# Will this change to a Trainium2 kernel pass its check?

The kernel runs 3 model parts in a row (falcon, hunyuan, whisper) on the 8 cores of one Trainium2 chip. It is written with Tile and Bass and kept as a source tree under src/, which a build step joins into one file. The check builds it, runs it in the instruction-level simulator with the race detector on, and compares the outputs with a reference. The source before the change passes.

## The change

~~~diff
--- a/src/common/exchange.py
+++ b/src/common/exchange.py
@@ -2,7 +2,7 @@
 from contextlib import ExitStack
 from typing import NamedTuple, Sequence
 from src.common.base import CHIP, NC
-from src.common.topology import address_of, arms, mask_of, reaching
+from src.common.topology import NEAR_ENGINES, address_of, arms, mask_of, reaching
 class Block(NamedTuple):
     tiles: list
     slots: int
@@ -89,10 +89,10 @@
         self.arrived(slot, due[0], aps)
     def pair(self, moves, group):
         by_parity = [moves(0), moves(1)]
-        share = 16 // len(by_parity[0])
+        share = len(NEAR_ENGINES) // len(by_parity[0])
         def plan(rank):
             return [
-                Move(range(n * share, (n + 1) * share), [(src, [(rank ^ flip, dst)]) for dst, src in pieces])
+                Move(NEAR_ENGINES[n * share : (n + 1) * share], [(src, [(rank ^ flip, dst)]) for dst, src in pieces])
                 for n, (flip, pieces) in enumerate(by_parity[rank % 2])
             ]
         self.deliver(plan, group, [dst for parity in by_parity for _, pieces in parity for dst, _ in pieces])
--- a/src/common/layout.py
+++ b/src/common/layout.py
@@ -48,7 +48,7 @@
     xot=(4, 5), mxt=(3, 7), acc=(0, 1, 2, 4, 5, 6),
     cacc=(0, 1), cs=(3, 4, 7, 3, 0, 1, 4, 7), css=(2,), ctp=(5,), cpv=(6,), m2t=(2,), coacc=(0, 1, 7),
     mean=(3,), var=(4,), gps=(6,), bps=(5,), xps=(6, 7),
-    up=(0, 1, 2, 3, 4, 5), dn=(6, 7, 6, 0, 1, 2) + (0, 1) * 4 + (0, 1, 3, 0), dsum=(3, 1),
+    up=(0, 1, 2, 3, 4, 5), dn=(6, 7, 6, 0, 1, 2) + (0, 1) * 6,
 )
 WHISPER = dict(
     mem0=R1 + 16896, mem1=R1 + 19456, mem2=R1 + 22016,
--- a/src/hunyuan/ffn.py
+++ b/src/hunyuan/ffn.py
@@ -1,7 +1,7 @@
 from src.common.base import ALU, AXX, BF, ENG, F32, block
 from src.common.evacuate import ACT, copy, gelu
 from src.common.ordering import hold, scoped, under
-from src.common.tensor import accumulate, chain
+from src.common.tensor import accumulate
 from src.common.topology import arms
 from src.hunyuan.config import D, HALF, HT, KT, NT, SL
 def alloc_ffn(k):
@@ -90,19 +90,6 @@
             nc.vector.tensor_tensor(t4[:, 1, :], t4[:, 0, :], k.gsl[:], ALU.mult)
             nc.vector.tensor_tensor(o[:], t4[:, 1, :], k.x2tok[:, tt, :], ALU.add)
         return [under(nc, f"down_finish{tt}", step) for step in (half, total, rows)]
-    def add(self, tt):
-        k, nc = self.k, self.k.nc
-        r = k.recv[tt]
-        hold(nc.sync, r[:])
-        with nc.named_scope(f"down_add{tt}"):
-            ps = k.bank("dsum", [128, SL], F32)
-            chain(nc, ps[:], [(k.ident[:], r[:, core, :]) for core in range(8)])
-        def rows():
-            t, o = k.t4.next(), k.o.next()
-            self.rows[tt] = o
-            nc.vector.tensor_tensor(t[:, 0, :], ps[:], k.gsl[:], ALU.mult)
-            nc.vector.tensor_tensor(o[:], t[:, 0, :], k.x2tok[:, tt, :], ALU.add)
-        return under(nc, f"down_add{tt}", rows)
     def deliver(self, tt):
         k, o = self.k, self.rows[tt]
         with k.nc.named_scope(f"down_deliver{tt}"):
--- a/src/whisper/cross_attn.py
+++ b/src/whisper/cross_attn.py
@@ -157,7 +157,8 @@
     for h in range(2):
         p = slice(64 * h, 64 * h + 64)
         nc.vector.tensor_tensor(out=k.cmix[p, 0:T], in0=k.oT[p, T * h : T * h + T], in1=k.norm[p, 0:T], op=ALU.mult)
-    nc.vector.tensor_tensor(out=k.cmix[64:128, T:], in0=k.oC[64:128, :], in1=k.norm[64:128, T : T + TC], op=ALU.mult)
+    c = slice(64, 128)
+    k.mixed = nc.vector.tensor_tensor(out=k.cmix[c, T:], in0=k.oC[c, :], in1=k.norm[c, T:], op=ALU.mult)
 @scoped
 def gather_cmix(k):
     k.exchange.broadcast(k.CO[:], k.cmix[:], "local", repeat="R p t -> S p R t")
--- a/src/whisper/loads.py
+++ b/src/whisper/loads.py
@@ -61,5 +61,5 @@
 def down_weights(k):
     k.w_down = weight(k, "w_down", D, 1, NM, frame="down")
     loads = k.w_down.loads()
-    return [[load] for load in loads[:3]], [loads[3:]]
+    return [[load] for load in loads[:3]], loads[3:]
 
--- a/src/whisper/plan.py
+++ b/src/whisper/plan.py
@@ -91,43 +91,42 @@
     self_transposes_c(k)
     run("D42")
     self_scores(k, 2)
-    run("k_bias own K00 K01")
+    run("k_bias own")
     self_softmax(k, 2)
+    run("D50")
     self_mix_transpose(k, (2,))
     self_mix(k, (2,))
     gather_mixC(k)
     k.res1 = residual(k, k.xb, 4, 0, "res1")
-    run("K10 K11 K20 K21")
-    run("M0 norms")
-    o_projection(k, lambda: run("T30 T31"), lambda: run("T40 K30"), lambda: run("K31"))
+    run("D51 D52 K00 K01 K10")
+    o_projection(k, lambda: run("K11 K20"), lambda: run("M0 K21"), lambda: run("norms"))
 def to_cross_mix(k, down):
     bg, run = k.bg, k.bg.run
+    down.settle()
     down.send(4)
     bg.loads += up_weights(k)
-    steps = down.steps(2)
-    run("T41")
+    steps = [*down.steps(2), *down.steps(3)]
+    step = lambda: steps.pop(0)()
+    run("T30 T31")
     fold_cq(k)
-    run("M2 K40")
+    run("T40 K30 K31")
+    spread_cq(k)
+    step()
+    run("M2 T41 T50")
     swap_k(k, 0, 4)
-    run("K41")
-    spread_cq(k)
-    steps.pop(0)()
-    run("T50 T51")
-    steps.pop(0)()
-    run("v_bias K50 K51")
-    steps.pop(0)()
+    step()
+    run("T51 K40 K41")
+    step()
+    cross_q(k, lambda: run("K50"))
     down.deliver(2)
-    run("M4")
-    bg.settle()
-    swap_k(k, 4, 6)
-    down.settle()
-    now, k.later = down_weights(k)
-    bg.loads += now
-    cross_q(k, lambda: run("V00"))
-    run("V01 V10")
+    run("K51 M4 v_bias")
     swap_cq(k)
     cross_q_tiles(k)
     bg.settle()
+    swap_k(k, 4, 6)
+    down.send(5)
+    now, k.later = down_weights(k)
+    bg.loads += now
     k.kv = "kv_late"
     k.res2 = residual(k, k.x1f, 5, 2, "res2", more=6)
     def value(f, load=True, swap=1):
@@ -136,12 +135,16 @@
         if swap:
             swap_v(k, f + 1 - swap, f + 1)
     value(0, swap=0)
+    step()
     value(1, swap=2)
+    step()
     value(2)
+    step()
     run("V30")
     cross_scores(k, 0)
     cross_max(k, 0)
     value(3)
+    down.deliver(3)
     cross_qc_tile(k)
     cross_exp(k, 0)
     cross_scores(k, 1)
@@ -149,6 +152,7 @@
     cross_exp(k, 1)
     k.nc.scalar.preload_act_table_set("gelu_apprx_tanh_and_others")
     value(4, load=False)
+    down.settle()
     cross_transpose(k, 0, 0)
     cross_transpose(k, 0, 1)
     cross_norm(k, 0)
@@ -162,32 +166,22 @@
     cross_out(k)
     gather_cmix(k)
 def to_output(k, down):
-    run = k.bg.run
-    k.bg.loads += k.later
-    for step in down.steps(3):
+    k.stream.behind(k.later, k.mixed)
+    for step in (*down.steps(4), *down.steps(5)):
         step()
-    run("D50 D51")
-    k.bg.settle()
-    keep_warm(k, 2, 6)
-    co_projection(k, lambda: keep_warm(k, 2, 3), lambda: keep_warm(k, 1, 3))
+    keep_warm(k, 13, 6)
+    co_projection(k, lambda: keep_warm(k, 3, 3), lambda: keep_warm(k, 2, 3))
     final_residual(k)
-    run("D52")
-    rows = down.add(4)
-    k.bg.settle()
-    rows()
     up_bias(k)
+    keep_warm(k, 6, 6)
     for engine in (k.nc.sync, k.nc.gpsimd):
         hold(engine, k.X2[:])
-    down.send(5)
-    down.deliver(3)
     down.deliver(4)
-    down.store(*range(5))
+    down.deliver(5)
+    down.store(*range(6))
     mlp(k)
     exchange_partials(k)
     settle_exit(k)
-    down.add(5)()
-    down.deliver(5)
-    down.store(5)
     k.exchange.settle("local")
     keep_warm(k, 9, 5)
     reduce_columns(k)
~~~

## Review

The diff moves down.steps, down.send, down.deliver and down.settle calls in src/whisper/plan.py and drops add from src/hunyuan/ffn.py. This look reads ffn.py up to the start of steps. Which tiles, banks and rings do steps, send, deliver and settle use, and how many buffers stand behind each?

~~~text
$ cat -n src/hunyuan/ffn.py | sed -n '1,80p'
1	from src.common.base import ALU, AXX, BF, ENG, F32, block
2	from src.common.evacuate import ACT, copy, gelu
3	from src.common.ordering import hold, scoped, under
4	from src.common.tensor import accumulate, chain
5	from src.common.topology import arms
6	from src.hunyuan.config import D, HALF, HT, KT, NT, SL
7	def alloc_ffn(k):
8	    k.hid = [k.at("hid", [128, 3, HT, 128], BF, plus=4608 * hf) for hf in range(2)]
9	    k.u3 = k.ring("u3", [128, 8, HALF], F32, 3)
10	    k.t4 = k.ring("t4", [128, 4, SL], F32, 2)
11	    k.o = k.ring("o", [128, SL], BF, NT)
12	@scoped
13	def prepare_up(k, k0, k1):
14	    nc = k.nc
15	    if k0 == 0:
16	        k.bps = k.bank("bps", [128, HT, 2], F32)
17	        k.bup = k.keep("bup", [128, HT])
18	    for kt in range(k0, k1):
19	        w, s, last = k.wup.row(kt), k.s3[:, kt, :], kt == KT - 1
20	        accumulate(nc, [(k.bps[:, ht, :], w[:, block(ht)], s, ht == 0 and kt == 0, last) for ht in range(HT)])
21	        nc.vector.tensor_scalar(k.wup.row(kt), k.wup.row(kt), k.modT[:, 2 * KT + kt:2 * KT + kt + 1], None, ALU.mult)
22	    if k1 == KT:
23	        nc.vector.tensor_reduce(k.bup[:], k.bps[:], AXX, ALU.add)
24	        nc.vector.tensor_tensor(k.bup[:], k.bup[:], k.vecT[:, k.vcol["b_up"]:k.vcol["b_up"] + HT], ALU.add)
25	def up_matmul(k, up, hf, ht, kts=None):
26	    k.wup.stationary(k.nc, up[:], lambda kt: k.cAll[hf][:, :, kt, :], block(ht), kts)
27	def up_finish(k, up, hf, ht):
28	    nc = k.nc
29	    u = k.u3.next()
30	    nc.vector.tensor_tensor(u[:], up[:], k.rall[:, :, HALF * hf:HALF * hf + HALF], ALU.mult)
31	    dst = k.hid[hf][:, :, ht, :].rearrange("p i (r j) -> p r i j", r=8)
32	    gelu(nc, dst, u[:].rearrange("p r (i j) -> p r i j", j=16), k.bup[:, ht:ht + 1])
33	@scoped
34	def up_first(k, meanwhile):
35	    ups = [k.bank("up", [128, 8, HALF], F32) for ht in range(HT)]
36	    for kt in range(KT):
37	        for ht in range(HT):
38	            up_matmul(k, ups[ht], 0, ht, [kt])
39	        if kt in meanwhile:
40	            meanwhile[kt]()
41	    for ht in range(HT):
42	        up_finish(k, ups[ht], 0, ht)
43	@scoped
44	def up_second(k, ht):
45	    up = k.bank("up", [128, 8, HALF], F32)
46	    up_matmul(k, up, 1, ht)
47	    up_finish(k, up, 1, ht)
48	class Down:
49	    def __init__(self, k):
50	        self.k, self.parts, self.rows = k, {}, {}
51	        self.ran = lambda last: None
52	        self.units = {f"D{tt}{c}": (lambda tt=tt, c=c: self.chunk(tt, c)) for tt in range(NT) for c in range(3)}
53	    def chunk(self, tt, c):
54	        k, nc = self.k, self.k.nc
55	        if c == 0:
56	            key, plus = (("part", 0), ("part", 2816), ("part", 5632), ("recv", 0), ("recv0", 0), ("recv0", 0))[tt]
57	            self.parts[tt] = k.at(key, [128, D], BF, "part", plus=plus)
58	        part, cols = self.parts[tt], slice(512 * c, min(512 * c + 512, D))
59	        d = k.bank("dn", [128, 512], F32)[:, 0:cols.stop - cols.start]
60	        self.ran(k.wdn.moving(nc, d, lambda ht: k.hid[tt // 3][:, tt % 3, ht, :], cols))
61	        return lambda: copy(nc, ACT, part[:, cols], d)
62	    def send(self, tt):
63	        k, how = self.k, dict(rearrange="R p (S n) -> S p R n", sizes={"n": SL})
64	        with k.nc.named_scope(f"down_send{tt}"):
65	            k.exchange.broadcast(k.recv[tt][:], self.parts[tt][:], "down" if tt else "sent", **how)
66	    def tile(self, tt):
67	        with self.k.nc.named_scope(f"down_tile{tt}"):
68	            for c in range(3):
69	                self.chunk(tt, c)()
70	        self.send(tt)
71	    def finish(self, tt):
72	        for step in self.steps(tt):
73	            step()
74	        self.deliver(tt)
75	    def steps(self, tt):
76	        k, nc = self.k, self.k.nc
77	        r, cell = k.recv[tt], {}
78	        def half():
79	            cell["t4"] = k.t4.next()
80	            nc.vector.tensor_tensor(cell["t4"][:], r[:, 0:4, :], r[:, 4:8, :], ALU.add)
~~~

Lines 53 to 65 of ffn.py place parts 4 and 5 both at key recv0, plus 0, and send(tt) reads parts[tt]; the rest of steps and deliver, after line 80, was not printed. The diff runs D50 to D52 above the send(4) of to_cross_mix. In src/whisper/plan.py, what stands between D42 and that send(4), and which function comes first?

~~~text
$ cat -n src/whisper/plan.py | sed -n '55,125p'
55	    k.lnA, out = feature_columns(k, k.rowsA, "lnA", "lnA", F32)
56	    out()
57	    qkv_bias(k)
58	    hold(k.nc.sync, k.x)
59	    load_rest(k)
60	    more_constants(k)
61	    ln1_normalize(k)
62	    run("D20 D21 D22")
63	    ln1_transpose(k)
64	    out = residual_columns(k)
65	    project_qkv(k, 0)
66	    project_qkv(k, 1)
67	    out()
68	    evacuate_qk(k)
69	    k.bg.settle()
70	    swap_c(k)
71	    down.send(2)
72	    project_qkv(k, 2)
73	    k.bg.loads += late_weights(k)
74	    self_transposes(k)
75	    run("D30")
76	    self_scores(k, 0)
77	    self_scores(k, 1)
78	    evacuate_v(k)
79	    run("D31 D32")
80	    self_softmax(k, 0)
81	    self_softmax(k, 1)
82	    k.bg.settle()
83	    down.send(3)
84	    self_mix_transpose(k, (0, 1))
85	    self_mix(k, (0, 1))
86	    gather_mixO(k)
87	    row_tables(k)
88	    late_constants(k)
89	    down.finish(1)
90	    run("D40 D41")
91	    self_transposes_c(k)
92	    run("D42")
93	    self_scores(k, 2)
94	    run("k_bias own K00 K01")
95	    self_softmax(k, 2)
96	    self_mix_transpose(k, (2,))
97	    self_mix(k, (2,))
98	    gather_mixC(k)
99	    k.res1 = residual(k, k.xb, 4, 0, "res1")
100	    run("K10 K11 K20 K21")
101	    run("M0 norms")
102	    o_projection(k, lambda: run("T30 T31"), lambda: run("T40 K30"), lambda: run("K31"))
103	def to_cross_mix(k, down):
104	    bg, run = k.bg, k.bg.run
105	    down.send(4)
106	    bg.loads += up_weights(k)
107	    steps = down.steps(2)
108	    run("T41")
109	    fold_cq(k)
110	    run("M2 K40")
111	    swap_k(k, 0, 4)
112	    run("K41")
113	    spread_cq(k)
114	    steps.pop(0)()
115	    run("T50 T51")
116	    steps.pop(0)()
117	    run("v_bias K50 K51")
118	    steps.pop(0)()
119	    down.deliver(2)
120	    run("M4")
121	    bg.settle()
122	    swap_k(k, 4, 6)
123	    down.settle()
124	    now, k.later = down_weights(k)
125	    bg.loads += now
~~~

The same lines of ffn.py pass the key recv0, the string "part" and an offset to k.at. Hazards named so far: part 5 may overwrite part 4 before its send, and a dn bank may be shared with a live tile. Where is at defined, and where are the keys recv and recv0 placed or used?

~~~text
$ grep -rnE 'def at\(|def bank\(|def ring\(|def keep\(|recv0|recv=|"recv"|\.recv\b|class (Stream|Background)|def (behind|settle|broadcast|deliver|arrived)\(' src
src/hunyuan/plan.py:54:    k.recv = [k.at("recv0", [128, 8, SL], BF)]
src/hunyuan/plan.py:56:    k.exchange.open(Block([*k.cAll, k.rall, k.x2tok, k.recv[0], k.outg[0]], 8))
src/hunyuan/plan.py:112:    load_between(k.recv[0][:])
src/hunyuan/plan.py:119:    k.recv += [k.at("recv", [128, 8, SL], BF, plus=2816 * i) for i in range(1, NT)]
src/hunyuan/plan.py:121:    return [*k.recv[1:], *k.outg[1:]]
src/hunyuan/ffn.py:56:            key, plus = (("part", 0), ("part", 2816), ("part", 5632), ("recv", 0), ("recv0", 0), ("recv0", 0))[tt]
src/hunyuan/ffn.py:65:            k.exchange.broadcast(k.recv[tt][:], self.parts[tt][:], "down" if tt else "sent", **how)
src/hunyuan/ffn.py:77:        r, cell = k.recv[tt], {}
src/hunyuan/ffn.py:95:        r = k.recv[tt]
src/hunyuan/ffn.py:106:    def deliver(self, tt):
src/hunyuan/ffn.py:113:    def settle(self):
src/common/arena.py:15:    def bank(self, name, shape, dtype, bank):
src/common/arena.py:50:    def at(self, key, shape, dtype, name=None, plus=0):
src/common/arena.py:52:    def keep(self, name, shape, dtype, frame=None):
src/common/arena.py:56:    def ring(self, key, shape, dtype, n=1, frame=None):
src/common/arena.py:62:    def bank(self, key, shape, dtype, at=None, name=None):
src/common/stream.py:10:class Stream:
src/common/stream.py:38:    def behind(self, loads, inst):
src/common/layout.py:17:    w_up2=92 * KB, w_up3=108 * KB, w_down1=124 * KB, w_down2=140 * KB, recv=156 * KB, part=168 * KB,
src/common/layout.py:40:    t4=R4, o=R4 + 5632, xb=R4 + 7168, u3=R4 + 17856, recv0=R1 + 25344, outg0=R1 + 28160, recv=R2, outg=R2 + 16896,
src/common/layout.py:85:               recv=24 * KB, rest=8 * KB)
src/common/layout.py:98:              recv=33792, cAll=16896, rall=3072, x2tok=2112)
src/common/layout.py:100:    down = _of(HUNYUAN, part=8448, w_down=16896, hid=9216, t4=5632, o=2112, recv0=5632, recv=16896, x2tok=2112)
src/common/layout.py:105:    late += _of(HUNYUAN, w_down=16896, t4=7744, recv0=5632)
src/common/exchange.py:52:    def broadcast(self, out, src, group=None, alone=False, **pattern):
src/common/exchange.py:85:    def deliver(self, plan, group, aps):
src/common/exchange.py:104:        def arrived(rank):
src/common/exchange.py:110:    def arrived(self, slot, count, aps):
src/common/exchange.py:112:    def settle(self, name):
src/common/context.py:30:    def keep(self, name, shape, dtype=F32, frame=None):
src/common/context.py:32:    def ring(self, key, shape, dtype, n=1, frame=None):
src/common/planner.py:53:    def settle(self, name, group, sent, us, prio):
src/common/planner.py:117:class Background:
src/common/planner.py:131:    def settle(self):
src/falcon/down.py:51:        return [Move.of(ALL_ENGINES if i == 1 else NEAR_ENGINES, part[:], [(rank ^ i, k.recv[s][:, i - 1, :])])]
src/falcon/down.py:54:    c = k.send(name + ".send", lambda: k.exchange.deliver(plan, "all", [k.recv[s][:, i - 1, :]]), [b], 8, lag)
src/falcon/down.py:55:    add = lambda: nc.vector.tensor_tensor(rest[:], rest[:], k.recv[s][:, i - 1, :], ALU.add)
src/falcon/plan.py:52:    k.recv = [k.at("recv", [P, 3, DC], BF, f"recv{s}", plus=s * 3 * KB) for s in range(NS)]
src/falcon/plan.py:54:    k.exchange.open(Block([*k.recv, *k.outbuf[: NS - 1], *tiles], 3 * NS + NS + len(tiles)))
~~~

Line 56 of ffn.py and line 40 of layout.py put parts 4 and 5 at the same R1 + 25344. In the new order D50 to D52 write part 5 between D42 and the send(4) at line 105 of plan.py, which reads part 4. What does at in src/common/arena.py do with a tile that already lies there: another address, a release, or nothing?

~~~text
$ cat -n src/common/arena.py | sed -n '1,75p'
1	from src.common.base import bytes_of
2	from src.common.layout import END
3	BANK = 2048
4	class Arena:
5	    def __init__(self, tc, stack):
6	        self.sbuf = stack.enter_context(tc.sbuf_pool(name="arena", bufs=1))
7	        self.psum = stack.enter_context(tc.psum_pool(name="banks", bufs=1))
8	        self.serial = 0
9	    def _name(self, name):
10	        self.serial += 1
11	        return f"{name}_{self.serial}"
12	    def tile(self, name, shape, dtype, offset):
13	        assert offset + bytes_of(shape, dtype) <= END, (name, shape, offset)
14	        return self.sbuf.tile(list(shape), dtype, name=self._name(name), offset=offset)
15	    def bank(self, name, shape, dtype, bank):
16	        return self.psum.tile(list(shape), dtype, name=self._name(name), offset=BANK * bank)
17	class Frame:
18	    def __init__(self, arena, spans):
19	        self.arena, self.spans = arena, [list(span) for span in spans]
20	    def take(self, size):
21	        for span in self.spans:
22	            if span[0] + size <= span[1]:
23	                span[0] += size
24	                return span[0] - size
25	        raise MemoryError(f"{size} bytes, left: {self.spans}")
26	    def tile(self, name, shape, dtype):
27	        return self.arena.tile(name, shape, dtype, self.take(bytes_of(shape, dtype)))
28	class Ring:
29	    def __init__(self, arena, name, shape, dtype, offset=0, n=1, banks=None):
30	        self.arena, self.name, self.shape, self.dtype = arena, name, shape, dtype
31	        self.offset, self.banks, self.turn = offset, banks, 0
32	        self.n = n if banks is None else len(banks)
33	    def next(self):
34	        k, self.turn = self.turn % self.n, self.turn + 1
35	        if self.banks is not None:
36	            return self.arena.bank(self.name, self.shape, self.dtype, self.banks[k])
37	        return self.arena.tile(self.name, self.shape, self.dtype, self.offset + k * bytes_of(self.shape, self.dtype))
38	class Turns:
39	    def __init__(self, tiles):
40	        self.tiles, self.turn = tiles, 0
41	    def next(self):
42	        self.turn += 1
43	        return self.tiles[(self.turn - 1) % len(self.tiles)]
44	class Memory:
45	    def __init__(self, arena, places, kept, banks, **frames):
46	        self.arena, self.places, self.banks = arena, places, banks
47	        self.kept = Frame(arena, kept)
48	        self.frames = {name: Frame(arena, spans) for name, spans in frames.items()}
49	        self.taken = dict.fromkeys(banks, 0)
50	    def at(self, key, shape, dtype, name=None, plus=0):
51	        return self.arena.tile(name or key, shape, dtype, self.places[key] + plus)
52	    def keep(self, name, shape, dtype, frame=None):
53	        return self.frame(frame).tile(name, shape, dtype)
54	    def frame(self, name):
55	        return self.kept if name is None else self.frames[name]
56	    def ring(self, key, shape, dtype, n=1, frame=None):
57	        if key in self.banks:
58	            return Ring(self.arena, key, shape, dtype, banks=self.banks[key])
59	        if key in self.places:
60	            return Ring(self.arena, key, shape, dtype, self.places[key], n)
61	        return Ring(self.arena, key, shape, dtype, self.frame(frame).take(n * bytes_of(shape, dtype)), n)
62	    def bank(self, key, shape, dtype, at=None, name=None):
63	        if at is None:
64	            banks = self.banks[key]
65	            at = banks[self.taken[key] % len(banks)]
66	            self.taken[key] += 1
67	        return self.arena.bank(name or key, shape, dtype, at)
~~~

The diff leaves parts 4 and 5 untouched in src/hunyuan/ffn.py. Another caller could change the place or moment of the sends. Where does src/ call send, chunk, the units D40 to D52, parts or Down, and does a wrapper delay a unit's returned copy?

~~~text
$ grep -rnE 'down\.|Down\(|\.parts|\.units|D4[0-9]|D5[0-9]' src
src/hunyuan/plan.py:111:    down.tile(0)
src/hunyuan/plan.py:116:    down.finish(0)
src/hunyuan/attention.py:13:    k.units = [{"id": (hf, h), "neg": k.neg.next()} for hf in range(2) for h in range(2)]
src/hunyuan/attention.py:15:        k.units[2 * hf]["mix"] = k.units[2 * hf + 1]["mix"] = k.mix.next()
src/hunyuan/attention.py:52:    unit = lambda n: k.units[n]
src/hunyuan/ffn.py:50:        self.k, self.parts, self.rows = k, {}, {}
src/hunyuan/ffn.py:52:        self.units = {f"D{tt}{c}": (lambda tt=tt, c=c: self.chunk(tt, c)) for tt in range(NT) for c in range(3)}
src/hunyuan/ffn.py:57:            self.parts[tt] = k.at(key, [128, D], BF, "part", plus=plus)
src/hunyuan/ffn.py:58:        part, cols = self.parts[tt], slice(512 * c, min(512 * c + 512, D))
src/hunyuan/ffn.py:65:            k.exchange.broadcast(k.recv[tt][:], self.parts[tt][:], "down" if tt else "sent", **how)
src/whisper/mlp.py:77:        row, hid = k.w_down.row(m), k.hid[:, m, :]
src/whisper/mlp.py:85:    k.drain.run("down", [k.hid, k.w_down.chunks[-1][0]], last)
src/whisper/plan.py:51:    k.bg.units.update(down.units)
src/whisper/plan.py:52:    down.ran = lambda last: setattr(k, "last", last)
src/whisper/plan.py:54:    down.tile(1)
src/whisper/plan.py:71:    down.send(2)
src/whisper/plan.py:83:    down.send(3)
src/whisper/plan.py:89:    down.finish(1)
src/whisper/plan.py:90:    run("D40 D41")
src/whisper/plan.py:92:    run("D42")
src/whisper/plan.py:105:    down.send(4)
src/whisper/plan.py:107:    steps = down.steps(2)
src/whisper/plan.py:119:    down.deliver(2)
src/whisper/plan.py:123:    down.settle()
src/whisper/plan.py:134:        run(" ".join(unit for unit in ("V%d0" % f, "V%d1" % f) if unit in bg.units), load=load)
src/whisper/plan.py:167:    for step in down.steps(3):
src/whisper/plan.py:169:    run("D50 D51")
src/whisper/plan.py:174:    run("D52")
src/whisper/plan.py:175:    rows = down.add(4)
src/whisper/plan.py:181:    down.send(5)
src/whisper/plan.py:182:    down.deliver(3)
src/whisper/plan.py:183:    down.deliver(4)
src/whisper/plan.py:184:    down.store(*range(5))
src/whisper/plan.py:188:    down.add(5)()
src/whisper/plan.py:189:    down.deliver(5)
src/whisper/plan.py:190:    down.store(5)
src/whisper/loads.py:63:    loads = k.w_down.loads()
src/schedule.py:23:    down = Down(h)
src/common/stream.py:20:        total = [16 * sum(len(load.parts) for load in group) for group in plan]
src/common/stream.py:26:                    for out, src in load.parts:
(48 lines in all)
~~~

The grep placed class Background at line 117 of src/common/planner.py. The order of part 4's copy, part 5's copy and send(4) depends on when run executes a unit and when settle executes the closing step. What do run and settle do with units in this file?

~~~text
$ cat -n src/common/planner.py | sed -n '110,150p'
110	                if not waits[u]:
111	                    del waits[u]
112	                    avail.append(u)
113	        assert not waits, "planner: unreachable ops, such as " + next(iter(waits)).name
114	def in_order(words, jobs):
115	    for word in words.split():
116	        jobs[word[0]](*map(int, word[1:]))
117	class Background:
118	    def __init__(self, stream, units, clash, mark):
119	        self.stream, self.units, self.clash, self.mark = stream, units, clash, mark
120	        self.evacuate, self.pending = None, ""
121	        self.loads = []
122	    def run(self, names, load=True):
123	        for name in names.split():
124	            assert not self.clash(self.pending, name), (self.pending, name)
125	            with self.stream.nc.named_scope("bg_" + name):
126	                after = self.units.pop(name)()
127	            self.settle()
128	            self.evacuate, self.pending = after, name
129	            if self.loads and load:
130	                self.stream.behind(self.loads.pop(0), self.mark())
131	    def settle(self):
132	        if self.evacuate:
133	            self.evacuate()
134	        self.evacuate, self.pending = None, ""
~~~

Memory.at only makes a pool tile at the fixed offset, and Background.run settles D42 before D50's copy, so part 5's tile and write come between part 4's copies and send(4). What do the library's pool and release texts say of an access to a tile after an overlapping tile has been allocated?

~~~text
$ grep -rnE '[Oo]verlap.*(tile|alloc|release)|[Rr]eleased|stale|deadlock|use.after|[Dd]eadlock' docs
(library or docs, not printed)
~~~

Line 14 of arena.py calls sbuf.tile with an explicit offset. Where does lib/ handle an explicit offset, overlapping tiles and an access after release?

~~~text
$ grep -rnE 'offset.*overlap|overlap.*(tile|pool)|[Ss]tale|after release|already released|[Dd]eadlock|uninit' lib/concourse
(library or docs, not printed)
~~~

The grep in docs pointed to docs/trainium-docs/programming-models/02-tile.md, line 48 on tiles placed by hand and line 62 on one of the refusals, but the decisive text was cut short. What happens when an older tile is read after the overlapping newer tile has been written?

~~~text
$ cat -n docs/trainium-docs/programming-models/02-tile.md | sed -n '46,66p'
(library or docs, not printed)
~~~

Line 48 of the Tile page says of tiles placed with an offset that the first write to one waits for the last use of those written before it on the same bytes, so no silent overwrite; D50's copy must wait for send(4), written later. On which engines does broadcast in src/common/exchange.py place the send, and what must precede it there?

~~~text
$ cat -n src/common/exchange.py | sed -n '28,107p'
28	        stack.push(self._leave)
29	    def _leave(self, failed, *_):
30	        if failed is None:
31	            self.close()
32	    def open(self, block):
33	        self.close()
34	        self.block = ExitStack()
35	        opened = self.tc.collective(replica_groups=CHIP, sems=block.slots, shared_outs=[t[:] for t in block.tiles])
36	        self.cc = self.block.enter_context(opened)
37	        self.slots, self.groups = list(self.cc.sems), {}
38	    def close(self):
39	        if self.block is not None:
40	            for name in self.groups:
41	                self.settle(name)
42	            self.block.close()
43	        self.block = None
44	    def slot(self):
45	        return self.slots.pop(0)
46	    def _group(self, name):
47	        if name is None:
48	            return None, {}
49	        if name not in self.groups:
50	            self.groups[name] = Group(self.slot())
51	        return self.groups[name], dict(local_sem=self.groups[name].slot)
52	    def broadcast(self, out, src, group=None, alone=False, **pattern):
53	        slot = self.slot()
54	        group, local = self._group(group)
55	        count = self.cc.remote_dma_broadcast_einops(out, src, remote_sem=slot, **pattern, **local)
56	        for rank in range(NC) if group else ():
57	            group.sent(rank, self.nc.gpsimd.remote_dma_broadcast_local_sem_inc, [src])
58	        self.cc.wait_inc(slot, count, acquire=[out], block_collective=alone)
59	    def send(self, slot, plan, group=None, then=None, engines=()):
60	        group, local = self._group(group)
61	        seen = set()
62	        for arm, rank in arms(self.tc, *engines):
63	            taken, moves, sources = 0, [], []
64	            for lanes, pieces in plan(rank):
65	                mask = mask_of(lanes)
66	                assert not mask & taken, (rank, lanes)
67	                taken |= mask
68	                aimed = []
69	                for src, dsts in pieces:
70	                    to = [(dst, address_of(arm, core, lanes)) for core, dst in dsts]
71	                    aimed.append(([src], [bass.Dst(dst, rid=pa.rid, pnc=pa.pnc, write_sem=slot.sem) for dst, pa in to]))
72	                    sources.append(src)
73	                if len(aimed) == 1:
74	                    moves.append(bass.RemoteDMATransfer(dma_engine_mask=mask, srcs=aimed[0][0], dsts=aimed[0][1]))
75	                else:
76	                    how = dict(pieces=aimed, alu_op=bass.HOSTGEN_ALU_COPY)
77	                    moves.append(bass.RemoteDMATransfer(dma_engine_mask=mask, **how))
78	            if moves:
79	                self.cc.remote_dma_fused(moves, **local)
80	            if rank not in seen and group:
81	                group.sent(rank, bin(taken).count("1"), sources)
82	            seen.add(rank)
83	            if then:
84	                then(rank)
85	    def deliver(self, plan, group, aps):
86	        slot, due = self.slot(), [arrivals(plan, rank) for rank in range(NC)]
87	        assert len(set(due)) == 1, due
88	        self.send(slot, plan, group)
89	        self.arrived(slot, due[0], aps)
90	    def pair(self, moves, group):
91	        by_parity = [moves(0), moves(1)]
92	        share = 16 // len(by_parity[0])
93	        def plan(rank):
94	            return [
95	                Move(range(n * share, (n + 1) * share), [(src, [(rank ^ flip, dst)]) for dst, src in pieces])
96	                for n, (flip, pieces) in enumerate(by_parity[rank % 2])
97	            ]
98	        self.deliver(plan, group, [dst for parity in by_parity for _, pieces in parity for dst, _ in pieces])
99	    def to_rank0(self, place, src, lanes=reaching, group=None, own=False, then=None, engines=()):
100	        slot = self.slot()
101	        senders = range(0 if own else 1, NC)
102	        def plan(rank):
103	            return [Move.of(lanes(rank, 0), src, [(0, place(rank))])] if rank in senders else []
104	        def arrived(rank):
105	            if rank == 0:
106	                self.arrived(slot, arrivals(plan, 0), [place(r) for r in senders])
107	                if then:
~~~

Lines 56 to 57 of exchange.py hand src to group.sent, and the send goes out through the collective; the engine of the broadcast itself was not shown. In the new order settle runs after send(4) and send(5). What do Group.sent and settle hold, and which engine waits on which sources?

~~~text
$ grep -rnE '^class Group|^    def |pending|source|wait|acquire|release|free|critical|self\.(count|due|srcs|aps)|group\.|groups' src/common/exchange.py
13:    def of(lanes, src, to):
18:class Group:
19:    def __init__(self, slot):
20:        self.slot, self.due, self.sources = slot, dict.fromkeys(range(NC), 0), {r: [] for r in range(NC)}
21:    def sent(self, rank, count, aps):
22:        self.due[rank] += count
23:        self.sources[rank] += aps
25:    def __init__(self, tc, stack):
29:    def _leave(self, failed, *_):
32:    def open(self, block):
35:        opened = self.tc.collective(replica_groups=CHIP, sems=block.slots, shared_outs=[t[:] for t in block.tiles])
37:        self.slots, self.groups = list(self.cc.sems), {}
38:    def close(self):
40:            for name in self.groups:
44:    def slot(self):
46:    def _group(self, name):
49:        if name not in self.groups:
50:            self.groups[name] = Group(self.slot())
51:        return self.groups[name], dict(local_sem=self.groups[name].slot)
52:    def broadcast(self, out, src, group=None, alone=False, **pattern):
57:            group.sent(rank, self.nc.gpsimd.remote_dma_broadcast_local_sem_inc, [src])
58:        self.cc.wait_inc(slot, count, acquire=[out], block_collective=alone)
59:    def send(self, slot, plan, group=None, then=None, engines=()):
63:            taken, moves, sources = 0, [], []
72:                    sources.append(src)
81:                group.sent(rank, bin(taken).count("1"), sources)
85:    def deliver(self, plan, group, aps):
90:    def pair(self, moves, group):
99:    def to_rank0(self, place, src, lanes=reaching, group=None, own=False, then=None, engines=()):
110:    def arrived(self, slot, count, aps):
111:        self.cc.wait_inc(slot, count, acquire=aps)
112:    def settle(self, name):
113:        group = self.groups[name]
114:        due, group.due = group.due, dict.fromkeys(range(NC), 0)
117:        sources, group.sources = group.sources, {r: [] for r in range(NC)}
120:            for ap in (ap for r in range(NC) for ap in sources[r]):
127:                self._settled(group, due[rank], sources[rank])
128:    def _settled(self, group, count, aps):
129:        self.cc.wait_inc(group.slot, count, acquire_for_writing=aps, block_collective=True)
~~~

Lines 112 to 129 of exchange.py show that settle takes the group's sources for writing in a wait on the local slot; the engine was not shown. D50's copy needs part 4's last use, and one settle now covers parts 4 and 5. Do lines 112 on join both sources in one wait, or can part 4 be released alone?

~~~text
$ cat -n src/common/exchange.py | sed -n '110,132p'
110	    def arrived(self, slot, count, aps):
111	        self.cc.wait_inc(slot, count, acquire=aps)
112	    def settle(self, name):
113	        group = self.groups[name]
114	        due, group.due = group.due, dict.fromkeys(range(NC), 0)
115	        if not any(due.values()):
116	            return
117	        sources, group.sources = group.sources, {r: [] for r in range(NC)}
118	        if len(set(due.values())) == 1:
119	            every = []
120	            for ap in (ap for r in range(NC) for ap in sources[r]):
121	                if not any(ap is one for one in every):
122	                    every.append(ap)
123	            self._settled(group, due[0], every)
124	            return
125	        for _, rank in arms(self.tc):
126	            if due[rank]:
127	                self._settled(group, due[rank], sources[rank])
128	    def _settled(self, group, count, aps):
129	        self.cc.wait_inc(group.slot, count, acquire_for_writing=aps, block_collective=True)
~~~

Lines 118 to 129 of exchange.py make one wait on every source of the group if the counts are equal, and otherwise one wait per rank on all of that rank's sources; either way parts 4 and 5 would be settled together. Does the check stop on the resulting cycle between part 4's last use and part 5's first write?

## Verdict

1. The change runs D50, D51 and D52 before send(4), sends part 5 before the last settle, and drops add.
2. ffn.py line 56 puts parts 4 and 5 both at recv0, plus 0 (layout.py line 40: R1 + 25344). Memory.at makes no copy and no other address.
3. Before, send(4) at plan.py line 105 and settle at line 123 preceded D50 at line 169, so part 4's last use came before part 5's first write.
4. Now Background.run closes D50's ACT copy into part 5 before send(4), which still reads part 4. By line 48 of the Tile page, the first write to a tile placed with an offset waits for the last use of those written before it on the same bytes. This closes silent overwrite, but turns the order round.
5. The first new settle precedes send(4). The next one follows send(4) and send(5); exchange.py lines 117 to 129 settle their sources together, in one acquire_for_writing wait or in one per rank. Part 4's last use is thus likely this wait, which follows the send of part 5, which needs D50 to D52 written. D50's copy waits for that wait: a cycle. Also send(4) follows copies that stand behind D50's copy on ACT.
6. Still open, not read: the dn banks, loads behind k.mixed, NEAR_ENGINES in pair, the t4 ring across steps, norm's width. They weigh less than the cycle, which the build likely refuses.

Forecast: deadlock.

## The check

~~~text
tile_stack_falcon_hunyuan_whisper.py: 52 modules, 3747 lines
E   concourse.bass_interp.DeadlockException: Deadlock detected!
E   Tile part_826_16448 (needed by I-16484, InstTensorCopy from src/common/evacuate.py:4) is waiting for a slot of tag 'offset=152160 bytes=2816 bufs=1 align_bytes=32' of pool 'arena' (bufs=1); all of that tag's slots are held by part_816_16388.
E   Tile dn_834_16486 (needed by I-16487, InstMatmult from src/common/tensor.py:3) is waiting for a slot of tag 'offset=2048 bytes=2048 bufs=1 align_bytes=32' of pool 'banks' (bufs=1); all of that tag's slots are held by dn_827_16449.
E   If the tiles on a line above must be live at the same time, raise bufs= for their tag or give some of them another tag.
E   If tiles on the same bytes must be live at the same time, give one of them other bytes, for example with offset= or a larger ring window.
Core 0 deadlocked waiting for tile slot part_826_16448 (space=SB, bytes=360448, tag=Some("offset=152160 bytes=2816 bufs=1 align_bytes=32_arena_95")) in I-16484
Core 0 deadlocked waiting for tile slot dn_834_16486 (space=PSUM, bytes=262144, tag=Some("offset=2048 bytes=2048 bufs=1 align_bytes=32_banks_98")) in I-16487
(cores stuck: [0]; every core's waits and its program are in check.log)
1 failed
~~~

## Finding the cause

The build names a part tile at offset 152160, 2816 bytes, waiting for the part tile before it, as parts 4 and 5 at recv0. Other bytes for part 5 would be one cure. Which tiles do Down's deliver, store and settle read, and does outg[0], which line 40 puts at R1 + 28160, stay in use?

~~~text
$ cat -n src/hunyuan/ffn.py | sed -n '70,125p'
70	        self.send(tt)
71	    def finish(self, tt):
72	        for step in self.steps(tt):
73	            step()
74	        self.deliver(tt)
75	    def steps(self, tt):
76	        k, nc = self.k, self.k.nc
77	        r, cell = k.recv[tt], {}
78	        def half():
79	            cell["t4"] = k.t4.next()
80	            nc.vector.tensor_tensor(cell["t4"][:], r[:, 0:4, :], r[:, 4:8, :], ALU.add)
81	            if tt:
82	                hold(nc.sync, r[:])
83	        def total():
84	            t4 = cell["t4"]
85	            nc.vector.tensor_tensor(t4[:, 0:2, :], t4[:, 0:2, :], t4[:, 2:4, :], ALU.add)
86	            nc.vector.tensor_tensor(t4[:, 0, :], t4[:, 0, :], t4[:, 1, :], ALU.add)
87	        def rows():
88	            t4, o = cell["t4"], k.o.next()
89	            self.rows[tt] = o
90	            nc.vector.tensor_tensor(t4[:, 1, :], t4[:, 0, :], k.gsl[:], ALU.mult)
91	            nc.vector.tensor_tensor(o[:], t4[:, 1, :], k.x2tok[:, tt, :], ALU.add)
92	        return [under(nc, f"down_finish{tt}", step) for step in (half, total, rows)]
93	    def deliver(self, tt):
94	        k, o = self.k, self.rows[tt]
95	        with k.nc.named_scope(f"down_deliver{tt}"):
96	            if tt == 0:
97	                k.outg[tt].share(k.exchange, o[:], "sent")
98	            else:
99	                k.outg[tt].to_rank0(k.exchange, o[:], own=True, group="down")
100	    def settle(self):
101	        self.k.exchange.settle("down")
102	    def store(self, *tts):
103	        k = self.k
104	        with k.nc.named_scope("down_store"):
105	            for _, rank in arms(k.tc, ENG.SP):
106	                if rank == 0:
107	                    for tt in tts:
108	                        k.outg[tt].store(k.nc.sync, k.out[block(tt), :])
~~~

Layout.py places outg0 2816 bytes above recv0, and line 100 counts 5632 bytes at recv0, twice one part. Which frames and which tiles occupy recv0, outg0 and part at the time of D50, in lines 25 to 110 of layout.py?

~~~text
$ cat -n src/common/layout.py | sed -n '8,87p'
8	    w_o=32 * KB,
9	    mix_in=48 * KB,
10	    outbuf=32 * KB,
11	    own=76 * KB,
12	    h2=64 * KB,
13	    x2=80 * KB,
14	    mix_src=88 * KB,
15	    x=92 * KB, xn=100 * KB, h=108 * KB, w_qkv=124 * KB, v=148 * KB, ka=153 * KB, qa=161 * KB, pt=169 * KB,
16	    mix=181 * KB, junk=182 * KB,
17	    w_up2=92 * KB, w_up3=108 * KB, w_down1=124 * KB, w_down2=140 * KB, recv=156 * KB, part=168 * KB,
18	    rest=181 * KB,
19	)
20	FALCON_KEPT = [(189 * KB, SHARED[0])]
21	FALCON_BANKS = dict(acc=(0, 1), s0=(2,), s1=(3,), st=(4,), pv=(6, 7))
22	R4 = 0
23	R0 = R4 + 24640
24	R5 = R0 + 32768
25	E1 = R5 + 13824
26	R2 = E1 + 21440
27	R1 = R2 + 34144
28	R3 = R1 + 30976
29	E2 = R3 + 16896
30	E3 = E2 + 23904
31	HUNYUAN = dict(
32	    wmodA=156 * KB, wmodB=167 * KB, cond=180 * KB, silt=180 * KB + 352, sil=180 * KB + 384, part66=180 * KB + 416,
33	    mods=R2, bm01r=R2 + 11264, wqkv=R2 + 16896, bqkvr=R2 + 28512, hrows=R2 + 29920,
34	    bqkv=R2 - 1056, sq=R2 - 1568, ss=R2 - 1184, hT=R2, zn=R2 + 30048, z=R3 + 5632,
35	    w_o=R1, w_cq=R0, w_co=R2, qT=R4, kT=R4 + 3072, V=R4 + 6144, pt=R4 + 8288, mix=R4 + 22112,
36	    memx=R3, wckv=R5 + 8192,
37	    p=R4, cpt=R4 + 4096, mix2=R4 + 7168, mix2T=R4 + 9984, q2=R4 + 12096, x2b=R4 + 13632, csq=R4 + 15744,
38	    qc=R5, cT=R5 + 3072, x2rows=R5 + 5184, rall=R5 + 8000, x2tok=R5 + 11072, cAll=R3,
39	    w_up=R1, part=R1 + 16896, w_down=R0, hid=R0 + 22528,
40	    t4=R4, o=R4 + 5632, xb=R4 + 7168, u3=R4 + 17856, recv0=R1 + 25344, outg0=R1 + 28160, recv=R2, outg=R2 + 16896,
41	)
42	EARLY = [(E1, R2 - 1568), (E2, E3)]
43	HUNYUAN_KEPT = [(E3, SHARED[0])]
44	HUNYUAN_BANKS = dict(
45	    condT=(5,), modps=(6, 7), b01ps=(5,), bqkvps=(6,), turnh=(4,),
46	    tp=(4, 5, 6, 7),
47	    e=(0, 2),
48	    xot=(4, 5), mxt=(3, 7), acc=(0, 1, 2, 4, 5, 6),
49	    cacc=(0, 1), cs=(3, 4, 7, 3, 0, 1, 4, 7), css=(2,), ctp=(5,), cpv=(6,), m2t=(2,), coacc=(0, 1, 7),
50	    mean=(3,), var=(4,), gps=(6,), bps=(5,), xps=(6, 7),
51	    up=(0, 1, 2, 3, 4, 5), dn=(6, 7, 6, 0, 1, 2) + (0, 1) * 6,
52	)
53	WHISPER = dict(
54	    mem0=R1 + 16896, mem1=R1 + 19456, mem2=R1 + 22016,
55	    memT=R1, w_coO=R0 + 22528, w_coC=R0 + 25088,
56	    P0=E1 + 17280, P1=E2,
57	)
58	WHISPER_EARLY = [(E1, R2), (E2, E3), (R4 + 9280, R4 + 17856)]
59	WHISPER_UP = [(E1 + 7680, E1 + 17280), (E2 + 17280, E2 + 19840), (E2 + 3200, E2 + 5760)]
60	WHISPER_DOWN = [(R2, R2 + 7680), (E2 + 5760, E2 + 10880)]
61	WHISPER_BESIDE = [(R3, E2), (R1 + 7680, R1 + 16896), (R5, R5 + 11072), (R4 + 17856, R0), (R0 + 31744, R5),
62	                  (R0 + 16896, R0 + 22528), (R2 + 16896, R2 + 19712)]
63	WHISPER_BEHIND = [(R1 + 16896, R1 + 25344)]
64	WHISPER_TAIL = [(R1, R1 + 7680)]
65	WHISPER_KEPT = WHISPER_BESIDE + WHISPER_BEHIND + WHISPER_TAIL
66	WHISPER_BANKS = dict(
67	    lnA=(5,), hT=(7, 5), b_qkv=(2,), xres=(3,), qk=(6,), v=(7,),
68	    qkT=(5,), qkcT=(7,), s=(6, 5, 7), sPT=(6,), smix=(5,),
69	    ahead=(2, 0, 1), memT=(0, 1), kv=(2, 3, 4), kv_late=(6, 7),
70	    x=(5, 6), gram=(7,),
71	    cqrows=(0,), cqgb=(5,), cq=(7,), cqT=(7,), cqcT=(5,),
72	    cs=(0, 3), PT=(0, 1, 3, 4), norm=(0,), co=(2,), coc=(5,),
73	    upgb=(4,), x2t=(7,), up=(0, 1, 2, 3, 4), dn=(7, 5, 0), ln3=(6,), red=(4,),
74	)
75	def _apart(what, spans):
76	    spans = sorted(spans)
77	    for (_, end), (start, _) in zip(spans, spans[1:]):
78	        assert end <= start, (what, end, start)
79	def _of(places, **sizes):
80	    return [(places[key], places[key] + size) for key, size in sizes.items()]
81	def check():
82	    for kept in (FALCON_KEPT, HUNYUAN_KEPT + EARLY, WHISPER_KEPT + WHISPER_EARLY, WHISPER_UP + WHISPER_DOWN):
83	        _apart("spans of a layer", kept + [SHARED])
84	    down = _of(FALCON, w_up0=32 * KB, outbuf=32 * KB, h2=12 * KB, own=3 * KB, x2=8 * KB, w_down1=32 * KB,
85	               recv=24 * KB, rest=8 * KB)
86	    first = _of(HUNYUAN, bm01r=5632, wqkv=11616, bqkvr=1056, hrows=192, bqkv=1056, sq=384, ss=128)
87	    _apart("hunyuan's first weights beside falcon's down phase", down + FALCON_KEPT + first + _of(HUNYUAN, part66=288, mods=2112))
~~~

Line 56 of src/hunyuan/plan.py opens an exchange block with recv[0] and outg[0], and line 111 runs tile 0. The later life of outg[0] decides whether R1 + 28160 is free. What do lines 50 to 125 do with outg, recv and the block?

~~~text
$ cat -n src/hunyuan/plan.py | sed -n '48,125p'
48	    k.qc = k.at("qc", [E, H, OWN], BF)
49	    k.cT = k.at("cT", [128, 2, KT, HALF], BF)
50	    k.x2rows = k.at("x2rows", [OWN, D], BF)
51	    k.rall = k.at("rall", [128, 8, OWN], F32)
52	    k.x2tok = k.at("x2tok", [128, NT, SL], BF)
53	    k.cAll = [k.at("cAll", [128, 8, KT, HALF], BF, plus=8448 * hf) for hf in range(2)]
54	    k.recv = [k.at("recv0", [128, 8, SL], BF)]
55	    k.outg = [Rows(k.at("outg0", [128, 8, SL], BF))]
56	    k.exchange.open(Block([*k.cAll, k.rall, k.x2tok, k.recv[0], k.outg[0]], 8))
57	    k.x2T = k.xpT
58	    split_mods(k)
59	    alloc_cross(k)
60	    q2 = [cq_group(k, 0), cq_group(k, 1)]
61	    cq_norm(k, 0, q2[0])
62	    p, pt = [cross_scores(k, 0)], []
63	    q2.append(cq_group(k, 2))
64	    cq_norm(k, 1, q2[1])
65	    p.append(cross_scores(k, 1))
66	    q2.append(cq_group(k, 3))
67	    cq_norm(k, 2, q2[2])
68	    pt.append(cross_turn(k, 0, p[0]))
69	    k.wup = Weight(k, "w_up", rows_apart(k.ins["w_up"]), KT, HID, 3)
70	    load_next()
71	    k.stream.plain(*k.wup.loads())
72	    p.append(cross_scores(k, 2))
73	    cross_values(k, 0, pt[0])
74	    cq_norm(k, 3, q2[3])
75	    pt.append(cross_turn(k, 1, p[1]))
76	    p.append(cross_scores(k, 3))
77	    cross_values(k, 1, pt[1])
78	    pt.append(cross_turn(k, 2, p[2]))
79	    warm_pe(k, 1, 2)
80	    turn_mix2(k, 0, 5)
81	    cross_values(k, 2, pt[2])
82	    pt.append(cross_turn(k, 3, p[3]))
83	    b0 = k.vcol["b_co"]
84	    nc.vector.tensor_tensor(k.x1T[:], k.x1T[:], spread(k.vecT[:, b0:b0 + KT], OWN), ALU.add)
85	    accs = [k.bank("coacc", [128, 4, OWN], F32) for _ in range(3)]
86	    co_part(k, accs, 0, 3)
87	    turn_mix2(k, 5, 8)
88	    cross_values(k, 3, pt[3])
89	    co_part(k, accs, 3, 5)
90	    turn_mix2(k, 8, KT)
91	    co_part(k, accs, 5, 8)
92	    co_part(k, accs, 8, KT)
93	def ffn_up(k, down, meanwhile, load_next, load_between):
94	    nc = k.nc
95	    centre(k)
96	    meanwhile()
97	    for k0, k1 in ((0, 3), (3, KT)):
98	        k.exchange.broadcast(k.cAll[0][:, :, k0:k1, :], k.cT[:, 0, k0:k1, :], "sent", repeat="R p m t -> S p R m t")
99	    deviation(k)
100	    k.exchange.broadcast(k.rall[:], k.rstd[:], "sent", repeat="R p t -> S p R t")
101	    k.exchange.broadcast(k.cAll[1][:], k.cT[:, 1, :, :], "sent", repeat="R p m t -> S p R m t")
102	    k.wdn = Weight(k, "w_down", rows_apart(k.ins["w_down"]), HT, D, 2)
103	    k.stream.after_arrival("w_down", k.wdn.loads(), k.rall[:])
104	    nc.scalar.preload_act_table(ACTF.Gelu_apprx_tanh)
105	    alloc_ffn(k)
106	    prepare_up(k, 0, KT)
107	    load_next()
108	    up_first(k, {4: lambda: residual_rows(k), 5: lambda: own_gate(k)})
109	    up_second(k, 0)
110	    up_second(k, 1)
111	    down.tile(0)
112	    load_between(k.recv[0][:])
113	    up_second(k, 2)
114	    up_second(k, 3)
115	    up_second(k, 4)
116	    down.finish(0)
117	    up_second(k, 5)
118	def down_tiles(k):
119	    k.recv += [k.at("recv", [128, 8, SL], BF, plus=2816 * i) for i in range(1, NT)]
120	    k.outg += [Rows(k.at("outg", [128, 8, SL], BF, plus=2816 * i)) for i in range(1, NT)]
121	    return [*k.recv[1:], *k.outg[1:]]
~~~

The frames of layout.py above line 88 come from another look; the lines from 88 on continue check(), which asserts that spans lie apart. Which spans name recv0 and part, and does any frame hand out R1 + 28160 while part 5 must live?

~~~text
$ cat -n src/common/layout.py | sed -n '88,120p'
88	    mods = _of(HUNYUAN, wmodA=11264, wmodB=11264, cond=352, silt=32, sil=32, part66=288)
89	    up = _of(FALCON, w_down1=16 * KB, w_down2=16 * KB, rest=8 * KB)
90	    _apart("hunyuan's modulation beside falcon's up phase", up + FALCON_KEPT + mods)
91	    x = [(FALCON["outbuf"], FALCON["outbuf"] + 24 * KB)]
92	    x.append((FALCON["outbuf"] + 24 * KB, FALCON["outbuf"] + 32 * KB))
93	    norm = _of(HUNYUAN, hT=16896, zn=4096, z=4224, memx=4096, w_o=30976, wckv=5632, qT=8288)
94	    first = [span for span in first if span[1] <= R2 + 29920]
95	    first = [span for span in first if span[0] >= R2 + 16896 or span[1] <= R2]
96	    _apart("hunyuan's x beside its first stages", x + norm + first + EARLY + HUNYUAN_KEPT)
97	    ffn = _of(HUNYUAN, w_up=16896, part=8448, w_down=16896, hid=9216, t4=6336, xb=2112, u3=4608,
98	              recv=33792, cAll=16896, rall=3072, x2tok=2112)
99	    _apart("whisper's first weights beside hunyuan's ffn", ffn + HUNYUAN_KEPT + WHISPER_EARLY)
100	    down = _of(HUNYUAN, part=8448, w_down=16896, hid=9216, t4=5632, o=2112, recv0=5632, recv=16896, x2tok=2112)
101	    down.append((R2 + 19712, R2 + 33792))
102	    down += _of(WHISPER, memT=7680)
103	    _apart("whisper's first stages beside hunyuan's down projection", down + HUNYUAN_KEPT + WHISPER_EARLY + WHISPER_BESIDE)
104	    late = _of(WHISPER, memT=7680, w_coO=2560, w_coC=1280) + WHISPER_DOWN[:1]
105	    late += _of(HUNYUAN, w_down=16896, t4=7744, recv0=5632)
106	    late += [(HUNYUAN["hid"] + 4608, HUNYUAN["hid"] + 9216), (R2 + 14080, R2 + 16896)]
107	    late += [(HUNYUAN["outg"] + 2816, HUNYUAN["outg"] + 16896)]
108	    _apart("whisper's x beside its own tiles", late + WHISPER_BESIDE + WHISPER_BEHIND + WHISPER_EARLY)
~~~

outg[0] is read by store(0), which the change leaves after send(5), so its bytes at R1 + 28160 are live. Parts 0 to 2 and recv[1] are candidates instead. Which whisper tiles are placed in the mem, w_coO, P0 and P1 places or the down, up, behind and early frames?

~~~text
$ grep -rnE 'WHISPER|k\.at\(|frame=|class Rows|class Kept|outg|\.keep\(|k\.ring\(' src/whisper
src/whisper/cross_attn.py:15:    full = k.keep("cqrows", [2, CW])
src/whisper/cross_attn.py:17:    k.cq_rows = k.keep("cqrows_hilo", [2, 2, CW], BF)
src/whisper/cross_attn.py:19:    k.row_of = k.keep("row_of", [2, 2, T], BF)
src/whisper/cross_attn.py:28:    k.cq_gb = k.keep("cq_gb", [T, 2, CW])
src/whisper/cross_attn.py:38:    tmp = k.keep("cq_tmp", [T, CW])
src/whisper/cross_attn.py:42:    k.cq = k.keep("cq", [T, CW], BF)
src/whisper/cross_attn.py:76:        k.c_mx, k.c_nm = (k.keep(n, [120, 2]) for n in ("c_mx", "c_nm"))
src/whisper/cross_attn.py:77:        k.c_sum = k.keep("c_sum", [120, 3])
src/whisper/cross_attn.py:78:        k.PT = k.keep("PT", [128, 12, 240], BF)
src/whisper/cross_attn.py:98:    k.P.append(k.at(f"P{j}", [120, 2 * HF], BF))
src/whisper/cross_attn.py:120:        k.c_rl = k.keep("c_rl", [120, 2])
src/whisper/cross_attn.py:121:        k.c_R = k.keep("c_R", [120, 2, T], BF)
src/whisper/cross_attn.py:122:        k.c_RC = k.keep("c_RC", [120, TC], BF)
src/whisper/cross_attn.py:136:    k.norm = k.keep("norm", [128, T + TC])
src/whisper/mlp.py:18:    k.res3 = k.keep("res3", [T, CW])
src/whisper/mlp.py:24:    bc = k.keep("ln3_bc", [128, 2, T])
src/whisper/mlp.py:25:    parts = k.keep("ln3_parts", [T, 2], BF)
src/whisper/mlp.py:26:    k.hid = k.keep("hid", [128, NM, T], BF)
src/whisper/mlp.py:27:    pre = k.keep("pre", [128, NM, T])
src/whisper/mlp.py:28:    gb = k.keep("upGB", [128, NM, 2])
src/whisper/mlp.py:53:    rstd = k.keep("ln3_rstd", [T, 1])[:]
src/whisper/mlp.py:73:    k.y3 = k.keep("y3", [128, NK, T], BF)
src/whisper/mlp.py:96:    k.yc = k.keep("yc", [T, CW], BF)
src/whisper/project.py:13:    k.xb = k.keep("xb", [80, 2, T])
src/whisper/project.py:18:    scaled = k.keep(name + "_g", [80, 2, T])
src/whisper/project.py:25:        final = k.keep(name + "_f", [80, 2, T])
src/whisper/project.py:39:    half = k.keep(name + "h", [80, 2, T], BF)
src/whisper/project.py:54:    raw = k.keep(name + "r", [80, 2, T], BF)
src/whisper/project.py:62:    st = k.keep(name + "_st", [T, 2])
src/whisper/project.py:63:    junk = k.keep(name + "_junk", [T, T])
src/whisper/project.py:71:    full = k.keep(name + "f", [80, 2, T])
src/whisper/project.py:77:    parts = k.keep(name + "_parts", [T, 2, 2], BF)
src/whisper/project.py:83:    rows = k.keep(name + "_rows", [4, T], BF)
src/whisper/project.py:93:    st = k.keep(name + "_tot", [T, 4])
src/whisper/project.py:106:    rstd = k.keep(name + "_rstd", [T, 1])
src/whisper/frames.py:12:    k.mem = {f: k.at(f"mem{f}", [128, D], BF) for f in range(AHEAD)}
src/whisper/frames.py:20:    k.memT[f] = k.keep(f"memT{f}", [128, NK, 128], BF, "early")
src/whisper/frames.py:26:        k.memT[f] = k.at("memT", [128, NK, 128], BF, f"memT{f}", plus=2560 * (f - AHEAD))
src/whisper/plan.py:24:    k.qkc_in = k.keep("qkc_in", [T, 2, 32], BF)
src/whisper/plan.py:25:    k.cqc = k.keep("cqc", [T, 64], BF)
(100 lines in all)
~~~

The grep before it stopped at lines 24 and 25 of whisper/plan.py. Where does it open its block, which shared tiles does it declare, and when do mem loads begin in lines 1 to 55?

~~~text
$ cat -n src/whisper/plan.py | sed -n '12,90p'
12	from src.whisper.mlp import (
13	    exchange_partials, final_residual, gather_output, mlp, reduce_columns, settle_exit, up_bias,
14	)
15	from src.whisper.project import o_projection, residual, residual_columns
16	from src.whisper.self_attn import (
17	    gather_mixC, gather_mixO, evacuate_qk, evacuate_v, ln1_normalize, ln1_transpose, project_qkv, self_mix,
18	    self_mix_transpose, self_scores, self_softmax, self_transposes, self_transposes_c, swap_c,
19	)
20	from src.whisper.vectors import constants, feature_columns, late_constants, more_constants, qkv_bias, row_tables
21	def take_rows(k, rows):
22	    k.x = rows.view(D, tokens=slice(0, T))
23	def receive_tiles(k):
24	    k.qkc_in = k.keep("qkc_in", [T, 2, 32], BF)
25	    k.cqc = k.keep("cqc", [T, 64], BF)
26	    k.MO = k.keep("MO", [128, NC, T], BF)
27	    k.MC = k.keep("MC", [128, 2, T], BF)
28	    k.X1 = k.keep("X1", [128, NK, T], BF)
29	    k.kx = k.keep("kx", [128, HF], BF)
30	    k.kco = k.keep("kco", [128, HF], BF)
31	    k.kcr = k.keep("kcr", [128, HF], BF)
32	    k.vr = k.keep("vr", [128, NF, 192], BF)
33	    k.vo = k.keep("vo", [128, NF, 128], BF)
34	    k.CO = k.keep("CO", [128, NC, T + TC], BF)
35	    k.X2 = k.keep("X2", [128, NK // 2, 256], BF)
36	    k.ST1 = k.keep("ST1", [128, T], BF)
37	    k.ST2 = k.keep("ST2", [128, T], BF)
38	    k.Y3 = k.keep("Y3", [128, NK * T], BF)
39	    k.OUT = Rows(k.keep("OUT", [T, NC, CW], BF))
40	    shared = [
41	        k.qkc_in, k.cqc, k.MO, k.MC, k.X1, k.kx, k.kcr, k.vr, k.vo, k.CO, k.X2, k.ST1, k.ST2, k.Y3, k.OUT,
42	    ]
43	    k.received = [t[:] for t in shared if t is not k.OUT]
44	    return shared
45	def start(k):
46	    k.nc.scalar.preload_act_table_set("natural_log_exp_and_others")
47	    core_registers(k)
48	    constants(k)
49	def to_x1(k, down):
50	    k.bg = background(k)
51	    k.bg.units.update(down.units)
52	    down.ran = lambda last: setattr(k, "last", last)
53	    run, warm = k.bg.run, lambda n, bank=4: keep_warm(k, n, bank)
54	    down.tile(1)
55	    k.lnA, out = feature_columns(k, k.rowsA, "lnA", "lnA", F32)
56	    out()
57	    qkv_bias(k)
58	    hold(k.nc.sync, k.x)
59	    load_rest(k)
60	    more_constants(k)
61	    ln1_normalize(k)
62	    run("D20 D21 D22")
63	    ln1_transpose(k)
64	    out = residual_columns(k)
65	    project_qkv(k, 0)
66	    project_qkv(k, 1)
67	    out()
68	    evacuate_qk(k)
69	    k.bg.settle()
70	    swap_c(k)
71	    down.send(2)
72	    project_qkv(k, 2)
73	    k.bg.loads += late_weights(k)
74	    self_transposes(k)
75	    run("D30")
76	    self_scores(k, 0)
77	    self_scores(k, 1)
78	    evacuate_v(k)
79	    run("D31 D32")
80	    self_softmax(k, 0)
81	    self_softmax(k, 1)
82	    k.bg.settle()
83	    down.send(3)
84	    self_mix_transpose(k, (0, 1))
85	    self_mix(k, (0, 1))
86	    gather_mixO(k)
87	    row_tables(k)
88	    late_constants(k)
89	    down.finish(1)
90	    run("D40 D41")
~~~

The diff changes down_weights at the end of src/whisper/loads.py. Which weights load when, and at what places?

~~~text
$ cat -n src/whisper/loads.py | sed -n '1,65p'
1	from src.common.base import BF, NC
2	from src.common.ordering import hold
3	from src.common.stream import Load
4	from src.common.vectors import rows_load, side_by_side
5	from src.common.weights import Weight, rows_along
6	from src.whisper.config import CW, D, NF, NK, NM, UP
7	from src.whisper.frames import AHEAD, load_frames
8	def weight(k, name, cols, per=None, n=NK, **how):
9	    return Weight(k, name, rows_along(k.ins[name][:, :], n), n, cols, per, **how)
10	def load_first(k):
11	    ins, early = k.ins, "early"
12	    k.w_qkv = [weight(k, "w_" + n, CW, frame=early) for n in "qkv"]
13	    k.w_ck = weight(k, "w_ck", 320, 5, frame=early)
14	    k.mem = {f: k.ahead(f"mem{f}", [128, D], BF) for f in range(AHEAD, NF)}
15	    k.w_cv = weight(k, "w_cv", 320, 5, frame=early)
16	    k.w_oO = k.ahead("w_oO", [128, NC, CW], BF)
17	    k.w_oC = k.ahead("w_oC", [128, 2, CW], BF)
18	    k.w_cq = weight(k, "w_cq", CW, frame=early)
19	    wo = ins["w_o"][:, :].rearrange("(i r) c -> r i c", r=320)
20	    mid = ins["w_o"][:, :].rearrange("(i r) c -> i r c", r=320)[:, 128:192].rearrange("i (s q) c -> i s (q c)", q=2)
21	    w_o = [Load(k.w_oO, [(k.w_oO[:, 0::2], wo[0:128]), (k.w_oO[:, 1::2], wo[192:320])])]
22	    w_o += [Load(k.w_oC, [(k.w_oC[:].rearrange("p q c -> p (q c)"), mid)])]
23	    w_qkv = [w.load(0) for w in k.w_qkv]
24	    k.rest = [w_o, [*load_frames(k, range(AHEAD, NF)), *k.w_cq.loads()]]
25	    k.first += [load.tile[:] for load in [*w_qkv, *k.w_ck.loads(), *w_o, *k.rest[1], *k.w_cv.loads()]]
26	    k.stream.section("whisper", [vectors(k), w_qkv])
27	def load_k(k, ap):
28	    k.stream.after_arrival("w_ck", k.w_ck.loads(), ap)
29	def load_rest(k):
30	    k.stream.section("whisper_rest", k.rest)
31	def vectors(k):
32	    rows = [
33	        ("rowsA", D, ("g_a", "b_a")), ("rowsB", D, ("g_c", "b_c", "g_m", "b_m")),
34	        ("rowsO", CW, ("b_o", "b_co", "b_down")), ("b_ck", 320, ("b_ck",)), ("b_cv", 320, ("b_cv",)),
35	        ("b_cq", CW, ("b_cq",)), ("b_up", UP, ("b_up",)),
36	    ]
37	    loads = []
38	    for name, width, inputs in rows:
39	        tile = k.ahead(name, [len(inputs), width], BF)
40	        setattr(k, name, tile)
41	        loads.append(rows_load(k, tile, inputs))
42	    k.b_qkv = k.ahead("b_qkv", [1, 3 * CW], BF)
43	    return loads + [side_by_side(k, k.b_qkv, ("b_q", "b_k", "b_v"), CW)]
44	def landed(k):
45	    for ap in k.first:
46	        hold(k.nc.sync, ap)
47	    k.first = []
48	def late_weights(k):
49	    k.w_coO = k.at("w_coO", [128, NC, CW], BF)
50	    k.w_coC = k.at("w_coC", [128, 4, CW], BF)
51	    k.nc.gpsimd.memset(k.w_coC[0:64], 0.0)
52	    wco = k.ins["w_co"][:, :].rearrange("(i r) c -> r i c", r=320)
53	    co = [Load(k.w_coO, [(k.w_coO[:, 0::2], wco[0:128])]), Load(k.w_coO, [(k.w_coO[:, 1::2], wco[192:320])])]
54	    co += [Load(k.w_coC, [(k.w_coC[64:128], wco[128:192])])]
55	    return [co, *([load] for load in k.w_cv.loads())]
56	def up_weights(k):
57	    landed(k)
58	    k.w_up = weight(k, "w_up", UP, 2, frame="up")
59	    loads = k.w_up.loads()
60	    return [loads[n : n + 2] for n in range(0, len(loads), 2)]
61	def down_weights(k):
62	    k.w_down = weight(k, "w_down", D, 1, NM, frame="down")
63	    loads = k.w_down.loads()
64	    return [[load] for load in loads[:3]], loads[3:]
~~~

Line 14 of loads.py makes the mem tiles from AHEAD on and line 24 builds their loads; line 12 of frames.py places the first mem tiles by key. The bytes of those first tiles lie within those of parts 0 to 2. When are these loaded and transposed, which units do that, and are their bytes free at D50?

~~~text
$ cat -n src/whisper/frames.py | sed -n '1,75p'
1	from src.common.base import BF
2	from src.common.evacuate import ACT, copy
3	from src.common.ordering import scoped
4	from src.common.stream import Load
5	from src.common.tensor import turn
6	from src.whisper.config import D, NF, NK
7	AHEAD = 3
8	def load_frames(k, fs):
9	    rows = k.ins["mem"][:, :].rearrange("(f p) d -> p f d", p=128)
10	    return [Load(k.mem[f], [(k.mem[f][:], rows[:, f])]) for f in fs]
11	def load_ahead(k):
12	    k.mem = {f: k.at(f"mem{f}", [128, D], BF) for f in range(AHEAD)}
13	    k.memT = {}
14	    k.stream.section("mem", [load_frames(k, range(AHEAD))])
15	def turn_frames(k, f, half, ps):
16	    k.last = turn(k.nc, [(ps[:, a, :], k.mem[f][:, 5 * half + a :: NK]) for a in range(5)], k.ident)
17	    return k.memT[f][:, 5 * half : 5 * half + 5, :]
18	@scoped
19	def turn_ahead(k, f):
20	    k.memT[f] = k.keep(f"memT{f}", [128, NK, 128], BF, "early")
21	    for half in range(2):
22	        ps = k.bank("ahead", [128, 5, 128], BF)
23	        copy(k.nc, ACT, turn_frames(k, f, half, ps), ps[:])
24	def alloc_frames(k):
25	    for f in range(AHEAD, NF):
26	        k.memT[f] = k.at("memT", [128, NK, 128], BF, f"memT{f}", plus=2560 * (f - AHEAD))
~~~

R1 + 28160 holds outg[0], and share and store on it are called at lines 97 and 108 of ffn.py. An earlier store(0) might free those bytes. Where is Rows defined, what do share and store do, and who else calls them?

~~~text
$ grep -rnE 'class Rows|def (share|store|view|to_rank0|hold)\b|outg|load_between|prefetch\(|meanwhile=|AHEAD|load_frames|down_tiles|exchange\.open|receive_tiles|to_x1|to_cross_mix' src
src/hunyuan/plan.py:29:def to_x1(k):
src/hunyuan/plan.py:55:    k.outg = [Rows(k.at("outg0", [128, 8, SL], BF))]
src/hunyuan/plan.py:56:    k.exchange.open(Block([*k.cAll, k.rall, k.x2tok, k.recv[0], k.outg[0]], 8))
src/hunyuan/plan.py:93:def ffn_up(k, down, meanwhile, load_next, load_between):
src/hunyuan/plan.py:112:    load_between(k.recv[0][:])
src/hunyuan/plan.py:118:def down_tiles(k):
src/hunyuan/plan.py:120:    k.outg += [Rows(k.at("outg", [128, 8, SL], BF, plus=2816 * i)) for i in range(1, NT)]
src/hunyuan/plan.py:121:    return [*k.recv[1:], *k.outg[1:]]
src/hunyuan/ffn.py:97:                k.outg[tt].share(k.exchange, o[:], "sent")
src/hunyuan/ffn.py:99:                k.outg[tt].to_rank0(k.exchange, o[:], own=True, group="down")
src/hunyuan/ffn.py:102:    def store(self, *tts):
src/hunyuan/ffn.py:108:                        k.outg[tt].store(k.nc.sync, k.out[block(tt), :])
src/hunyuan/ahead.py:96:    def store():
src/hunyuan/ahead.py:106:    k.exchange.open(Block([k.Kall, k.Vall, *k.mixg, outbuf], 6))
src/whisper/frames.py:7:AHEAD = 3
src/whisper/frames.py:8:def load_frames(k, fs):
src/whisper/frames.py:12:    k.mem = {f: k.at(f"mem{f}", [128, D], BF) for f in range(AHEAD)}
src/whisper/frames.py:14:    k.stream.section("mem", [load_frames(k, range(AHEAD))])
src/whisper/frames.py:25:    for f in range(AHEAD, NF):
src/whisper/frames.py:26:        k.memT[f] = k.at("memT", [128, NK, 128], BF, f"memT{f}", plus=2560 * (f - AHEAD))
src/whisper/plan.py:23:def receive_tiles(k):
src/whisper/plan.py:49:def to_x1(k, down):
src/whisper/plan.py:103:def to_cross_mix(k, down):
src/whisper/loads.py:7:from src.whisper.frames import AHEAD, load_frames
src/whisper/loads.py:14:    k.mem = {f: k.ahead(f"mem{f}", [128, D], BF) for f in range(AHEAD, NF)}
src/whisper/loads.py:24:    k.rest = [w_o, [*load_frames(k, range(AHEAD, NF)), *k.w_cq.loads()]]
src/whisper/background.py:6:from src.whisper.frames import AHEAD, alloc_frames, turn_frames
src/whisper/background.py:72:            if f >= AHEAD:
src/schedule.py:11:from src.whisper.frames import AHEAD, load_ahead, turn_ahead
src/schedule.py:20:    hunyuan.to_x1(h)
src/schedule.py:22:    turn = lambda: [turn_ahead(w, f) for f in range(AHEAD)]
src/schedule.py:24:    hunyuan.ffn_up(h, down, turn, load_next=lambda: load_whisper(w), load_between=lambda ap: load_k(w, ap))
src/schedule.py:25:    tiles = [*hunyuan.down_tiles(h), *whisper.receive_tiles(w)]
src/schedule.py:26:    program.exchange.open(Block(tiles, 11 + 20))
src/schedule.py:27:    whisper.take_rows(w, h.outg[0])
src/schedule.py:29:    whisper.to_x1(w, down)
src/schedule.py:30:    whisper.to_cross_mix(w, down)
src/common/handover.py:3:class Rows:
src/common/handover.py:8:    def share(self, exchange, src, group=None):
src/common/handover.py:10:    def to_rank0(self, exchange, src, lanes=reaching, cut=slice(None), **how):
(49 lines in all)
~~~

Schedule.py line 27 hands outg[0] to whisper as k.x, read in its first stages, and frames.py shows that mem tiles are ahead work. The grep put Rows at line 3 of src/common/handover.py. What do view, share and store touch, and may store(0) come right after finish(1)?

~~~text
$ cat -n src/common/handover.py | sed -n '1,45p'
1	from src.common.base import NC
2	from src.common.topology import reaching
3	class Rows:
4	    def __init__(self, tile):
5	        self.tile = tile
6	    def __getitem__(self, key):
7	        return self.tile[key]
8	    def share(self, exchange, src, group=None):
9	        exchange.broadcast(self.tile[:], src, group, repeat="R p f -> S p R f")
10	    def to_rank0(self, exchange, src, lanes=reaching, cut=slice(None), **how):
11	        exchange.to_rank0(lambda rank: self.tile[:, rank, cut], src, lanes, **how)
12	    def view(self, width, first=0, count=NC, tokens=slice(None)):
13	        return self.tile[tokens, first : first + count, :].rearrange("p r n -> p (r n)")[:, 0:width]
14	    def store(self, queue, out, first=0, count=NC, cut=slice(None)):
15	        dst = out.rearrange("p (r n) -> p r n", r=count)[:, :, cut]
16	        return queue.dma_start(dst, self.tile[:, first : first + count, cut])
~~~

Handover.py lines 14 to 16 make the store one DMA read of outg[0]. Does part 5 at recv0 plus 2816, with store(0) moved before D50, build and pass?

The build names part_826 at offset 152160, 2816 bytes, needed by a TensorCopy and held by part_816. Line 56 of ffn.py puts parts 4 and 5 both at recv0. The change moves D50 to D52 in plan.py ahead of send(4), so D50's copy waits for part 4's last use, which is written later, and part 4's sources are settled together with part 5's. The dn tile on the next line is likely a consequence, as its bank waits for that copy. Other bytes for part 5 would lift that wait. R1 + 28160, the 2816 bytes above part 4, hold outg[0], which store(*range(6)) reads in to_output. Storing tile 0 right after finish(1) ends that tile before D50, and the checks in layout.py already reserve recv0=5632.

~~~diff
--- a/src/hunyuan/ffn.py
+++ b/src/hunyuan/ffn.py
@@ -53,7 +53,7 @@
     def chunk(self, tt, c):
         k, nc = self.k, self.k.nc
         if c == 0:
-            key, plus = (("part", 0), ("part", 2816), ("part", 5632), ("recv", 0), ("recv0", 0), ("recv0", 0))[tt]
+            key, plus = (("part", 0), ("part", 2816), ("part", 5632), ("recv", 0), ("recv0", 0), ("recv0", 2816))[tt]
             self.parts[tt] = k.at(key, [128, D], BF, "part", plus=plus)
         part, cols = self.parts[tt], slice(512 * c, min(512 * c + 512, D))
         d = k.bank("dn", [128, 512], F32)[:, 0:cols.stop - cols.start]
--- a/src/whisper/plan.py
+++ b/src/whisper/plan.py
@@ -87,6 +87,7 @@
     row_tables(k)
     late_constants(k)
     down.finish(1)
+    down.store(0)
     run("D40 D41")
     self_transposes_c(k)
     run("D42")
@@ -178,7 +179,7 @@
         hold(engine, k.X2[:])
     down.deliver(4)
     down.deliver(5)
-    down.store(*range(6))
+    down.store(*range(1, 6))
     mlp(k)
     exchange_partials(k)
     settle_exit(k)
~~~

The slot wait on the part tile goes away, because part 5 waits for an early DMA store instead of a later send. The build likely finishes and the check likely passes. The open risk is a late reader of k.x, which lies in outg[0], or a dn bank shared with a live tile.

~~~text
tile_stack_falcon_hunyuan_whisper.py: 52 modules, 3748 lines
Relative error of output 0 in the simulator: 4.741e-03
Relative error of output 1 in the simulator: 5.486e-03
Relative error of output 2 in the simulator: 7.074e-03
1 passed
~~~

The fix was run again with one part left out at a time (lines of the changed kernel):
- src/hunyuan/ffn.py:56: needed; without it: E   concourse.bass_interp.DeadlockException: Deadlock detected!
- src/whisper/plan.py:90: needed; without it: E   AssertionError: relative error 4.243747e-01 > 2e-2 in output 1
- src/whisper/plan.py:181: needed; without it: E   concourse.bass_interp.DeadlockException: Deadlock detected!

## Why

Line 56 of src/hunyuan/ffn.py places parts 4 and 5 on the same bytes, recv0 plus 0. The change runs D50 to D52 in src/whisper/plan.py before down.send(4), which reads part 4, so part 5's first write stands ahead of later uses of part 4. The build stopped: part_826 waited for the slot held by part_816. Restoring recv0 plus 0 in the fix brought a deadlock back. The runs do not isolate whether send(4) or the joint settle closed the cycle. With the final store put back to range(6), a deadlock came as well. In these runs, part 5 on part 4's bytes passed with D50 written after send(4) and its settle, and failed with D50 before them, where part 5 on outg[0]'s bytes passed once store(0), the last use of outg[0], came before D50.

Read before the verdict: src/hunyuan/ffn.py:1-80, src/whisper/plan.py:55-125, src/common/arena.py:1-75, src/common/planner.py:110-150, docs/trainium-docs/programming-models/02-tile.md:46-66, src/common/exchange.py:28-107, src/common/exchange.py:110-132.
